# Will this change to a Trainium2 kernel pass its check?

The kernel runs 3 model parts in a row (gemma, jetmoe, whisper) on the 8 cores of one Trainium2 chip. It is written with Tile and Bass and kept as a source tree under src/, which a build step joins into one file. The check builds it, runs it in the instruction-level simulator with the race detector on, and compares the outputs with a reference. The source before the change passes.

## The change

~~~diff
--- a/src/jetmoe/body.py
+++ b/src/jetmoe/body.py
@@ -5,7 +5,7 @@
 from src.common.sync import section, shift_code
 from src.jetmoe.combine import finish_sums, hand_on, send_rows, start_sums
 from src.jetmoe.config import (
-    AHEAD, BATCHES, COMPLETE, DOWN, E, LAST, N_GROUPS, N_PIECES, SEND_BEHIND, SENDS, TB,
+    AHEAD, BATCHES, COMPLETE, DOWN, E, LAST, N_GROUPS, N_PIECES, SEND_BEHIND, SENDS, SHARED_AT, TB,
 )
 from src.jetmoe.dispatch import (
     evacuate_gathered, evacuate_half, evacuate_tile, gather_tile, norm_scales, slot_scales_prepare, sum_squares,
@@ -13,13 +13,12 @@
 )
 from src.jetmoe.down import copy_rows, cut_windows, down_pieces, turn_windows
 from src.jetmoe.overflow import recompute_dense
-from src.jetmoe.plan import LATE
+from src.jetmoe.plan import DOWN_BANKS, LATE
 from src.jetmoe.route import load_slots_in_use, load_window_starts
-from src.jetmoe.routed import (
-    Projection, activate_gate, gate_projection, multiply_up, up_projection_rest, up_projection_start,
-)
+from src.jetmoe.routed import activate_gate, gate_projection, multiply_up, up_projection
 from src.jetmoe.shared import (
-    shared_activate, shared_gather_send, shared_products, shared_rows_exchange, shared_turn, take_shared_rows,
+    shared_activate, shared_down_bank, shared_down_products, shared_gather_send, shared_products, shared_rows_exchange,
+    shared_turn, take_shared_rows,
 )
 LEAP = {DVE: 22, ACT: 160, POOL: 203}
 def preload(k, function):
@@ -48,36 +47,37 @@
     k.hidden += shared_gather_send(k, 1)
 def connect_hidden(k):
     k.hidden_tiles()
-    k.ex_hidden = open_exchange(k, [k.hs_all], 6, 0, "b", patient=False)
+    k.ex_hidden = open_exchange(k, [k.hs_all], 6, 1, "b", patient=False)
 def connect(k, following):
     k.received_tiles(following)
     remote = [k.s_recv, *k.y_recv, k.following]
     k.ex = open_exchange(k, remote, SENDS, 1, "a", patient=False)
 def shared_expert(k):
     play(k, "load_slots", STAGES)
-def gate_section(k, p):
+def gate_up_section(k, p):
     nc = k.nc
-    with section(k.tc, "gate") as done:
+    with section(k.tc, "gate_up") as done:
         k.shape_reg = nc.tensor.shape_register(0)
         nc.tensor.move_shape([k.shape_reg], [[(1, k.n_slots)]])
         shared_activate(k, TB - 1, p)
         gate_projection(k, p)
         activate_gate(k, p)
-        used = [k.hsT[-1], k.hs_last, k.sg_last, k.rstd, k.c.ident, k.sg, k.hT, k.rs_wide, k.pick, k.slot_rstd, *k.bank]
-        done(p.tile3, 4, *used, *k.ring.read())
-def up_start_section(k, p):
-    with section(k.tc, "up_start") as done:
-        p.up = Projection(k, p, 1)
-        up_projection_start(k, p)
-        done(p.started, 1, k.hT, *k.bank, *k.ring.read())
-def up_section(k, p):
-    with section(k.tc, "up") as done:
-        up_projection_rest(k, p)
+        up_projection(k, p)
+        multiply_up(k, p)
+        used = [k.hsT[-1], k.hs_last, k.sg_last, k.rstd, k.c.ident, k.rs_wide, k.pick, k.slot_rstd]
+        done(p.tile3, 4, *used, k.hid, *k.bank, *k.ring.read())
+        done(p.upped, N_BANKS, k.sg, k.hT)
+def down_start_section(k, p):
+    with section(k.tc, "down_start") as done:
+        p.down = Reader(k.ring, k.nc.tensor, p, 2 * N_PIECES, len(DOWN), P, spent=p.spent)
+        down_pieces(k, p, range(SHARED_AT))
+        k.nc.tensor.wait_ge(p.upped, N_BANKS)
+        for b in range(TB):
+            shared_down_products(k, p, b)
         take_shared_rows(k, p)
-        multiply_up(k, p)
-        done(p.sent, TB, k.s_send, k.hs_all, k.wsd)
-        done(p.summed, TB, k.hid, k.c.zeros, *k.bank, *k.ring.read())
-        done(p.upped, N_BANKS, k.sg, k.hT)
+        done(p.sent, TB, k.s_send, k.hs_all, k.wsd, *(shared_down_bank(k, b) for b in range(2)))
+        summing = [k.bank[b] for b, (first, _) in enumerate(DOWN_BANKS) if first < DOWN[0][3]]
+        done(p.summed, TB, k.hid, *summing, *k.ring.read())
 def down_section(k, p):
     with section(k.tc, "down") as done:
         for i, groups in enumerate(BATCHES):
@@ -85,8 +85,7 @@
         done(p.rows[N_GROUPS - 1], 2, k.yw, k.c.ident, k.hid, *k.bank)
         for n, i in enumerate(k.ring.last_pieces()):
             done(p.spent, n + 1, k.ring.slots[i % k.ring.n])
-        p.down = Reader(k.ring, k.nc.tensor, p, 2 * N_PIECES, len(DOWN), P, spent=p.spent)
-        down_pieces(k, p, range(0, COMPLETE[0] + 2))
+        down_pieces(k, p, range(SHARED_AT, COMPLETE[0] + 2))
         turn_windows(k, p, 0)
         turn_windows(k, p, 1)
         down_pieces(k, p, range(COMPLETE[0] + 2, len(DOWN)))
@@ -101,13 +100,12 @@
         k.nc.gpsimd.wait_ge(k.ring.freed, SEND_BEHIND)
 def routed_expert(k):
     p = k.p
-    gate_section(k, p)
+    gate_up_section(k, p)
     k.hidden += shared_gather_send(k, 2)
     load_window_starts(k)
-    up_start_section(k, p)
     for arrival in k.hidden:
         k.ex_hidden.arrive(arrival)
-    up_section(k, p)
+    down_start_section(k, p)
     k.free("hs_all")
 def overflow_check(k):
     flag = k.nc.values_load(k.flag[:], min_val=0, max_val=N_CORES * E + E)
@@ -115,6 +113,7 @@
         recompute_dense(k)
 def down_and_sums(k, between):
     shared_rows_exchange(k)
+    k.ex_hidden.settle()
     written = {DVE: k.hid, ACT: k.s_send, POOL: k.rstd}
     shift_code(k.nc, {which: (n, written[which]) for which, n in LEAP.items()})
     down_section(k, k.p)
--- a/src/jetmoe/config.py
+++ b/src/jetmoe/config.py
@@ -21,7 +21,7 @@
 N_PIECES = ND * F // PIECE
 BLOCKS_PER_PIECE = PIECE // P
 RING = 12
-UP_START = 11
+SHARED_AT = 4
 BANKWISE = 3
 GROUPS = ((0, 6), (6, 4), (10, 3), (13, 3))
 N_GROUPS = len(GROUPS)
--- a/src/jetmoe/layer.py
+++ b/src/jetmoe/layer.py
@@ -57,6 +57,6 @@
         return self.tile(name + "_last" * (i == LAST), f"{name}{i}", [P, 2, batch_width(i)])
 class Pipeline(Signals):
     def __init__(self, k):
-        names = ("started", "tile3", "scales", "gated", "silu", "scaled", "upped", "filled", "summed", "taken", "sent", "spent")
+        names = ("tile3", "scales", "gated", "silu", "scaled", "upped", "filled", "summed", "sent", "spent")
         super().__init__(k.sems, *names, **dict.fromkeys(("full", "cut", "turned", "rows"), N_GROUPS))
 
--- a/src/jetmoe/routed.py
+++ b/src/jetmoe/routed.py
@@ -3,10 +3,10 @@
 from src.common.ring import Reader, Sums, spans
 from src.common.sync import in_turn
 from src.jetmoe.config import (
-    BANKWISE, BLOCKS_PER_PIECE, CAP, ND, NF, N_PIECES, PER_BANK, STRIDE, TB, UP_START,
+    BANKWISE, BLOCKS_PER_PIECE, CAP, ND, NF, N_PIECES, PER_BANK, STRIDE, TB,
 )
 from src.jetmoe.dispatch import slot_scales
-from src.jetmoe.shared import shared_down_products, shared_turn
+from src.jetmoe.shared import shared_turn
 def slots_matmul(k, out, lhsT, rhs, first, **how):
     if not first:
         out, rhs = (ap.shape_from_register(k.shape_reg) for ap in (out, rhs))
@@ -23,8 +23,7 @@
             before.pop((j, f), lambda: None)()
             start, last = j == 0 and sums.opens(f), j == ND - 1
             mm = slots_matmul(k, sums[f], piece[:, ts(at, P)], k.hT[:, j, :], j == 0, start=start, stop=last)
-            sems = [p.started] if (self.phase, j, f) == (1, 0, 0) else []
-            self.reader.took(i, mm, *sems, *[p.filled] * (last and sums.completes(f)))
+            self.reader.took(i, mm, *[p.filled] * (last and sums.completes(f)))
         assert not before
 def hidden_sums(k):
     return Sums(k.bank, spans(NF, PER_BANK), CAP, STRIDE)
@@ -42,22 +41,11 @@
     projection.run(rows(3, 5, range(last)))
     wait(p.scales, 2)
     projection.run(rows(3, 5, (last,)) + rows(5, ND, range(NF)))
-def up_projection_start(k, p):
+def up_projection(k, p):
     wait = k.nc.tensor.wait_ge
     freed = {(0, PER_BANK * b): lambda b=b: wait(p.gated, b + 1) for b in range(N_BANKS)}
     order = [(j, f) for first, n in hidden_sums(k).spans for j in range(BANKWISE) for f in range(first, first + n)]
-    p.up.run(order + [(j, f) for j in range(BANKWISE, UP_START) for f in range(NF)], freed)
-def up_projection_rest(k, p):
-    for b in range(TB):
-        j = UP_START + b
-        p.up.run([(j, f) for f in range(NF - 1)])
-        if b:
-            k.nc.tensor.wait_ge(p.sent, b)
-        p.up.run([(j, NF - 1)])
-        shared_down_products(k, p, b)
-    j = UP_START + TB
-    p.up.run([(j, f) for f in range(NF)], {(j, NF - 1): lambda: k.nc.tensor.wait_ge(p.sent, TB)})
-    p.up.run([(j, f) for j in range(UP_START + TB + 1, ND) for f in range(NF)])
+    Projection(k, p, 1).run(order + [(j, f) for j in range(BANKWISE, ND) for f in range(NF)], freed)
 def activate_gate(k, p):
     sums, nc = hidden_sums(k), k.nc
     def scale(dst, src):
--- a/src/jetmoe/shared.py
+++ b/src/jetmoe/shared.py
@@ -45,30 +45,27 @@
     nj, tokens, mine = P // 16, slice(*HIDDEN[n]), k.hsT[n]
     return [
         k.ex_hidden.everyone(
-            k.hs_all[:, js, tokens], src, "R (j i) f -> S (R i) j f", sizes={"j": js.stop - js.start}, tracked=False,
-            later=True,
+            k.hs_all[:, js, tokens], src, "R (j i) f -> S (R i) j f", sizes={"j": js.stop - js.start}, later=True,
         )
         for src, js in ((mine[:, 0, :], slice(0, nj)), (mine[0:FSB, 1, :], slice(nj, FSJ)))
     ]
-def shared_down_place(k):
-    return k.bank[N_BANKS - 1][:, 512 - DSL : 512]
+def shared_down_bank(k, b):
+    return k.bank[N_BANKS - 2 + b % 2]
+def shared_down_place(k, b):
+    return shared_down_bank(k, b)[:, ts(b // 2, DSL)]
 def shared_down_products(k, p, b):
+    if b >= 2:
+        k.nc.tensor.wait_ge(p.sent, b - 1)
     for j in range(FSJ):
         mm = k.nc.tensor.matmul(
-            shared_down_place(k), k.hs_all[:, j, ts(b, P)], k.wsd[:, j, :],
-            start=False, stop=j == FSJ - 1, skip_group_check=True,
+            shared_down_place(k, b), k.hs_all[:, j, ts(b, P)], k.wsd[:, j, :],
+            start=j == 0, stop=j == FSJ - 1, skip_group_check=True,
         )
         p(mm, *[p.summed] * (j == FSJ - 1))
 def take_shared_rows(k, p):
-    nc = k.nc
     for b in range(TB):
-        nc.scalar.wait_ge(p.summed, b + 1)
-        copy = take(nc, ACT, k.s_send[:, b, :], shared_down_place(k))
-        if b < TB - 1:
-            copy.then_inc(p.taken, 1)
-            nc.scalar.wait_ge(p.taken, b + 1)
-            copy = nc.scalar.activation(shared_down_place(k), k.c.zero_columns(DSL), AF.Copy)
-        copy.then_inc(p.sent, 1)
+        k.nc.scalar.wait_ge(p.summed, b + 1)
+        take(k.nc, ACT, k.s_send[:, b, :], shared_down_place(k, b)).then_inc(p.sent, 1)
 def shared_rows_exchange(k):
     rows = k.s_recv[:].rearrange("m (r f) -> m r f", r=N_CORES)
     k.ex.everyone(rows, k.s_send[:], rearrange="R (S i) b f -> S (i b) R f")
~~~

## Review

The change merges the gate and up sections, moves the shared down products into a new section down_start on two PSUM banks, and makes the hidden exchange tracked. What does src/jetmoe/body.py hold around these sections, in order?

~~~text
$ cat -n src/jetmoe/body.py | sed -n '1,80p'
1	from src.common.exchange import open_exchange
2	from src.common.hw import ACT, AF, DVE, N_BANKS, N_CORES, P, POOL
3	from src.common.order import play
4	from src.common.ring import Reader
5	from src.common.sync import section, shift_code
6	from src.jetmoe.combine import finish_sums, hand_on, send_rows, start_sums
7	from src.jetmoe.config import (
8	    AHEAD, BATCHES, COMPLETE, DOWN, E, LAST, N_GROUPS, N_PIECES, SEND_BEHIND, SENDS, TB,
9	)
10	from src.jetmoe.dispatch import (
11	    evacuate_gathered, evacuate_half, evacuate_tile, gather_tile, norm_scales, slot_scales_prepare, sum_squares,
12	    transpose_tile,
13	)
14	from src.jetmoe.down import copy_rows, cut_windows, down_pieces, turn_windows
15	from src.jetmoe.overflow import recompute_dense
16	from src.jetmoe.plan import LATE
17	from src.jetmoe.route import load_slots_in_use, load_window_starts
18	from src.jetmoe.routed import (
19	    Projection, activate_gate, gate_projection, multiply_up, up_projection_rest, up_projection_start,
20	)
21	from src.jetmoe.shared import (
22	    shared_activate, shared_gather_send, shared_products, shared_rows_exchange, shared_turn, take_shared_rows,
23	)
24	LEAP = {DVE: 22, ACT: 160, POOL: 203}
25	def preload(k, function):
26	    k.nc.scalar.preload_act_table(dict(silu=AF.Silu)[function])
27	STAGES = dict(
28	    preload=preload, squares=sum_squares, transpose=transpose_tile, gather=gather_tile, take=evacuate_tile, half=evacuate_half,
29	    norms=norm_scales, prepare_scales=slot_scales_prepare, gathered=evacuate_gathered,
30	    products=shared_products, activate=shared_activate, turn=shared_turn, load_slots=load_slots_in_use,
31	)
32	def early_tiles(k, step):
33	    order = (
34	        "squares:0 transpose:0 gather:0 take:0",
35	        "transpose:1 gather:1 half:1:0:act half:1:1:dve squares:1 preload:silu",
36	        "products:0",
37	        """norms:0:2 products:1 activate:0 activate:1 squares:2 transpose:2 gather:2 take:2 norms:2:3 products:2
38	        turn:0 turn:1 activate:2""",
39	    )
40	    play(k, order[step], STAGES)
41	    if step == TB - 1:
42	        k.hidden = shared_gather_send(k, 0)
43	def last_tile(k):
44	    order = """
45	        squares:3 transpose:3 gather:3 half:3:0:dve norms:3:4 half:3:1:dve turn:2 products:3 gathered prepare_scales
46	    """
47	    play(k, order, STAGES)
48	    k.hidden += shared_gather_send(k, 1)
49	def connect_hidden(k):
50	    k.hidden_tiles()
51	    k.ex_hidden = open_exchange(k, [k.hs_all], 6, 0, "b", patient=False)
52	def connect(k, following):
53	    k.received_tiles(following)
54	    remote = [k.s_recv, *k.y_recv, k.following]
55	    k.ex = open_exchange(k, remote, SENDS, 1, "a", patient=False)
56	def shared_expert(k):
57	    play(k, "load_slots", STAGES)
58	def gate_section(k, p):
59	    nc = k.nc
60	    with section(k.tc, "gate") as done:
61	        k.shape_reg = nc.tensor.shape_register(0)
62	        nc.tensor.move_shape([k.shape_reg], [[(1, k.n_slots)]])
63	        shared_activate(k, TB - 1, p)
64	        gate_projection(k, p)
65	        activate_gate(k, p)
66	        used = [k.hsT[-1], k.hs_last, k.sg_last, k.rstd, k.c.ident, k.sg, k.hT, k.rs_wide, k.pick, k.slot_rstd, *k.bank]
67	        done(p.tile3, 4, *used, *k.ring.read())
68	def up_start_section(k, p):
69	    with section(k.tc, "up_start") as done:
70	        p.up = Projection(k, p, 1)
71	        up_projection_start(k, p)
72	        done(p.started, 1, k.hT, *k.bank, *k.ring.read())
73	def up_section(k, p):
74	    with section(k.tc, "up") as done:
75	        up_projection_rest(k, p)
76	        take_shared_rows(k, p)
77	        multiply_up(k, p)
78	        done(p.sent, TB, k.s_send, k.hs_all, k.wsd)
79	        done(p.summed, TB, k.hid, k.c.zeros, *k.bank, *k.ring.read())
80	        done(p.upped, N_BANKS, k.sg, k.hT)
~~~

Those lines show three sections, gate, up_start and up, the middle one ending in done on started with all banks. What follows in down_section, routed_expert and down_and_sums, and in what order?

~~~text
$ cat -n src/jetmoe/body.py | sed -n '80,150p'
80	        done(p.upped, N_BANKS, k.sg, k.hT)
81	def down_section(k, p):
82	    with section(k.tc, "down") as done:
83	        for i, groups in enumerate(BATCHES):
84	            done(p.rows[groups[-1]], 2, k.y_send[i])
85	        done(p.rows[N_GROUPS - 1], 2, k.yw, k.c.ident, k.hid, *k.bank)
86	        for n, i in enumerate(k.ring.last_pieces()):
87	            done(p.spent, n + 1, k.ring.slots[i % k.ring.n])
88	        p.down = Reader(k.ring, k.nc.tensor, p, 2 * N_PIECES, len(DOWN), P, spent=p.spent)
89	        down_pieces(k, p, range(0, COMPLETE[0] + 2))
90	        turn_windows(k, p, 0)
91	        turn_windows(k, p, 1)
92	        down_pieces(k, p, range(COMPLETE[0] + 2, len(DOWN)))
93	        turn_windows(k, p, 2)
94	        turn_windows(k, p, 3)
95	        for which in (DVE, ACT):
96	            for groups in ((0, 1), (2, 3)):
97	                for g in groups:
98	                    cut_windows(k, p, g, which)
99	                for g in groups:
100	                    copy_rows(k, p, g, which)
101	        k.nc.gpsimd.wait_ge(k.ring.freed, SEND_BEHIND)
102	def routed_expert(k):
103	    p = k.p
104	    gate_section(k, p)
105	    k.hidden += shared_gather_send(k, 2)
106	    load_window_starts(k)
107	    up_start_section(k, p)
108	    for arrival in k.hidden:
109	        k.ex_hidden.arrive(arrival)
110	    up_section(k, p)
111	    k.free("hs_all")
112	def overflow_check(k):
113	    flag = k.nc.values_load(k.flag[:], min_val=0, max_val=N_CORES * E + E)
114	    with k.tc.If(flag > 0):
115	        recompute_dense(k)
116	def down_and_sums(k, between):
117	    shared_rows_exchange(k)
118	    written = {DVE: k.hid, ACT: k.s_send, POOL: k.rstd}
119	    shift_code(k.nc, {which: (n, written[which]) for which, n in LEAP.items()})
120	    down_section(k, k.p)
121	    k.free(*(f"slot{i}" for i in range(k.ring.n)))
122	    k.finished_tiles()
123	    k.rows = {i: send_rows(k, i) for i in AHEAD}
124	    k.ex_root = open_exchange(k, k.finished, len(BATCHES), 0, "c")
125	    for i in AHEAD:
126	        for g in BATCHES[i]:
127	            start_sums(k, g)
128	        finish_batch(k, i)
129	        hand_on(k, i)
130	    k.handed = k.copied
131	    between()
132	    for g in BATCHES[LAST]:
133	        start_sums(k, g)
134	    k.rows[LAST] = send_rows(k, LAST)
135	    k.ex_root.meet(*k.finished)
136	    k.ex.settle()
137	    overflow_check(k)
138	def finish_batch(k, i):
139	    k.ex.arrive(k.rows[i])
140	    for g in BATCHES[i]:
141	        finish_sums(k, g)
142	def finish_last(k):
143	    finish_batch(k, LAST)
144	    k.map.let_go()
145	    k.free(*LATE)
~~~

Body.py lines 102-111 give the order gate, send, starts, up_start, arrivals, up, free. This look turns to src/jetmoe/routed.py: how do gate_projection, activate_gate and multiply_up signal and wait on gated, filled, upped and sums of the banks?

~~~text
$ cat -n src/jetmoe/routed.py | sed -n '1,80p'
1	from src.common.hw import AF, ALU, N_BANKS, P, ts
2	from src.common.products import combine
3	from src.common.ring import Reader, Sums, spans
4	from src.common.sync import in_turn
5	from src.jetmoe.config import (
6	    BANKWISE, BLOCKS_PER_PIECE, CAP, ND, NF, N_PIECES, PER_BANK, STRIDE, TB, UP_START,
7	)
8	from src.jetmoe.dispatch import slot_scales
9	from src.jetmoe.shared import shared_down_products, shared_turn
10	def slots_matmul(k, out, lhsT, rhs, first, **how):
11	    if not first:
12	        out, rhs = (ap.shape_from_register(k.shape_reg) for ap in (out, rhs))
13	    return k.nc.tensor.matmul(out, lhsT, rhs, skip_group_check=True, **how)
14	class Projection:
15	    def __init__(self, k, p, phase):
16	        self.k, self.p, self.phase, self.sums = k, p, phase, hidden_sums(k)
17	        self.reader = Reader(k.ring, k.nc.tensor, p, phase * N_PIECES, N_PIECES, P)
18	    def run(self, order, before=()):
19	        k, p, sums, before = self.k, self.p, self.sums, dict(before)
20	        for j, f in order:
21	            i, at = divmod(j * NF + f, BLOCKS_PER_PIECE)
22	            piece = self.reader.piece(i)
23	            before.pop((j, f), lambda: None)()
24	            start, last = j == 0 and sums.opens(f), j == ND - 1
25	            mm = slots_matmul(k, sums[f], piece[:, ts(at, P)], k.hT[:, j, :], j == 0, start=start, stop=last)
26	            sems = [p.started] if (self.phase, j, f) == (1, 0, 0) else []
27	            self.reader.took(i, mm, *sems, *[p.filled] * (last and sums.completes(f)))
28	        assert not before
29	def hidden_sums(k):
30	    return Sums(k.bank, spans(NF, PER_BANK), CAP, STRIDE)
31	def gate_projection(k, p):
32	    last, wait = NF - 1, k.nc.tensor.wait_ge
33	    projection = Projection(k, p, 0)
34	    def rows(first, end, blocks):
35	        return [(j, f) for j in range(first, end) for f in blocks]
36	    projection.run(rows(0, 2, range(last)))
37	    shared_turn(k, TB - 1, p)
38	    projection.run(rows(2, 3, range(last)))
39	    wait(p.tile3, 4)
40	    projection.run(rows(0, 3, (last,)))
41	    slot_scales(k, p, k.bank[N_BANKS - 1][:, STRIDE : STRIDE + CAP])
42	    projection.run(rows(3, 5, range(last)))
43	    wait(p.scales, 2)
44	    projection.run(rows(3, 5, (last,)) + rows(5, ND, range(NF)))
45	def up_projection_start(k, p):
46	    wait = k.nc.tensor.wait_ge
47	    freed = {(0, PER_BANK * b): lambda b=b: wait(p.gated, b + 1) for b in range(N_BANKS)}
48	    order = [(j, f) for first, n in hidden_sums(k).spans for j in range(BANKWISE) for f in range(first, first + n)]
49	    p.up.run(order + [(j, f) for j in range(BANKWISE, UP_START) for f in range(NF)], freed)
50	def up_projection_rest(k, p):
51	    for b in range(TB):
52	        j = UP_START + b
53	        p.up.run([(j, f) for f in range(NF - 1)])
54	        if b:
55	            k.nc.tensor.wait_ge(p.sent, b)
56	        p.up.run([(j, NF - 1)])
57	        shared_down_products(k, p, b)
58	    j = UP_START + TB
59	    p.up.run([(j, f) for f in range(NF)], {(j, NF - 1): lambda: k.nc.tensor.wait_ge(p.sent, TB)})
60	    p.up.run([(j, f) for j in range(UP_START + TB + 1, ND) for f in range(NF)])
61	def activate_gate(k, p):
62	    sums, nc = hidden_sums(k), k.nc
63	    def scale(dst, src):
64	        by_slot = k.slot_rstd[:].rearrange("p (a s) -> p a s", a=1).to_broadcast(list(dst.shape))
65	        return lambda: combine(nc, dst, src, by_slot, ALU.mult)
66	    def silu(values):
67	        return lambda: nc.scalar.activation(values, values, AF.Silu)
68	    gates = [k.sg[:, first : first + n, :] for first, n in sums.spans]
69	    in_turn(p.filled, [(nc.vector, scale(gate, sums.all_of(b)), p.gated) for b, gate in enumerate(gates)])
70	    in_turn(p.gated, [(nc.scalar, silu(gate), p.silu) for gate in gates])
71	    in_turn(p.silu, [(nc.vector, scale(gate, gate), p.scaled) for gate in gates])
72	def multiply_up(k, p):
73	    sums = hidden_sums(k)
74	    k.nc.vector.wait_ge(p.scaled, N_BANKS)
75	    def multiply(b, first, n):
76	        blocks = slice(first, first + n)
77	        return lambda: combine(k.nc, k.hid[:, blocks, :], sums.all_of(b), k.sg[:, blocks, :], ALU.mult)
78	    in_turn(p.filled, [(k.nc.vector, multiply(b, *span), p.upped) for b, span in enumerate(sums.spans)], N_BANKS)
~~~

Routed.py signals filled per bank. This look turns to src/jetmoe/shared.py: how are hsT, hs_all, wsd and s_send filled, read and sent, and what does later mean beside tracked there?

~~~text
$ cat -n src/jetmoe/shared.py | sed -n '1,80p'
1	from src.common.hw import ACT, AF, ALU, BF16, N_BANKS, N_CORES, P, ts
2	from src.common.products import accumulate, take, transpose_all
3	from src.jetmoe.config import DSL, FSA, FSB, FSJ, FSL, HIDDEN, ND, TB
4	def shared_bank(k, b):
5	    return k.bank[(0, 7)[b % 2]]
6	def shared_products(k, b):
7	    out = shared_bank(k, b)[:, 0 : 2 * FSL].rearrange("p (n f) -> p n f", n=2)
8	    k.products.append(accumulate(k.nc, out, [(k.xT[:, j, ts(b, P)], k.ws[:, :, j, :]) for j in range(ND)]))
9	def shared_activate(k, b, p=None):
10	    nc, bank = k.nc, shared_bank(k, b)
11	    rs = k.rstd[:, b : b + 1]
12	    def by_block(ap):
13	        return ap.rearrange("p (i j) -> p j i", j=FSJ)
14	    sg, hs = (k.sg_s, k.hs[b]) if p is None else (k.sg_last, k.hs_last)
15	    act = nc.scalar.activation(sg[:], bank[:, 0:FSL], AF.Silu, scale=rs)
16	    if p is not None:
17	        act.then_inc(p.tile3, 1)
18	        nc.vector.wait_ge(p.tile3, 1)
19	    mult = nc.vector.scalar_tensor_tensor(
20	        hs[:].rearrange("p (j i) -> p j i", j=FSJ), by_block(bank[:, FSL : 2 * FSL]), rs, by_block(sg[:]),
21	        ALU.mult, ALU.mult,
22	    )
23	    if p is not None:
24	        mult.then_inc(p.tile3, 1)
25	def turned_place(k, b):
26	    bank, at = ((7, 0), (7, 2 * P), (0, 0), (7, 0))[b]
27	    return k.bank[bank][:].bitcast(BF16)[:, at : at + 2 * P]
28	def shared_turn(k, b, p=None):
29	    nc, tb, hs = k.nc, turned_place(k, b), k.hs[b] if p is None else k.hs_last
30	    if p is not None:
31	        nc.tensor.wait_ge(p.tile3, 2)
32	    turn = transpose_all(
33	        nc, k.c.ident[:], [(tb[:, 0:P], hs[:, 0:FSA]), (tb[0:FSB, P : 2 * P], hs[:, FSA:FSL])]
34	    )
35	    if p is not None:
36	        turn.then_inc(p.tile3, 1)
37	        nc.scalar.wait_ge(p.tile3, 3)
38	    n = next(n for n, (_, last) in enumerate(HIDDEN) if b * P < last)
39	    mine, at = k.hsT[n], slice(b * P - HIDDEN[n][0], (b + 1) * P - HIDDEN[n][0])
40	    take(nc, ACT, mine[:, 0, at], tb[:, 0:P])
41	    copy = take(nc, ACT, mine[0:FSB, 1, at], tb[0:FSB, P : 2 * P])
42	    if p is not None:
43	        copy.then_inc(p.tile3, 1)
44	def shared_gather_send(k, n):
45	    nj, tokens, mine = P // 16, slice(*HIDDEN[n]), k.hsT[n]
46	    return [
47	        k.ex_hidden.everyone(
48	            k.hs_all[:, js, tokens], src, "R (j i) f -> S (R i) j f", sizes={"j": js.stop - js.start}, tracked=False,
49	            later=True,
50	        )
51	        for src, js in ((mine[:, 0, :], slice(0, nj)), (mine[0:FSB, 1, :], slice(nj, FSJ)))
52	    ]
53	def shared_down_place(k):
54	    return k.bank[N_BANKS - 1][:, 512 - DSL : 512]
55	def shared_down_products(k, p, b):
56	    for j in range(FSJ):
57	        mm = k.nc.tensor.matmul(
58	            shared_down_place(k), k.hs_all[:, j, ts(b, P)], k.wsd[:, j, :],
59	            start=False, stop=j == FSJ - 1, skip_group_check=True,
60	        )
61	        p(mm, *[p.summed] * (j == FSJ - 1))
62	def take_shared_rows(k, p):
63	    nc = k.nc
64	    for b in range(TB):
65	        nc.scalar.wait_ge(p.summed, b + 1)
66	        copy = take(nc, ACT, k.s_send[:, b, :], shared_down_place(k))
67	        if b < TB - 1:
68	            copy.then_inc(p.taken, 1)
69	            nc.scalar.wait_ge(p.taken, b + 1)
70	            copy = nc.scalar.activation(shared_down_place(k), k.c.zero_columns(DSL), AF.Copy)
71	        copy.then_inc(p.sent, 1)
72	def shared_rows_exchange(k):
73	    rows = k.s_recv[:].rearrange("m (r f) -> m r f", r=N_CORES)
74	    k.ex.everyone(rows, k.s_send[:], rearrange="R (S i) b f -> S (i b) R f")
~~~

Shared.py lines 48-49 show tracked and later but do not explain them. Hazards to weigh: PSUM sharing of two banks and down sums, a second start wiping another group's pending bits, ring waits on spent, arrivals before settle. How does src/common/exchange.py use tracked, later and the fourth argument?

~~~text
$ cat -n src/common/exchange.py | sed -n '1,80p'
1	from concourse.kernels.custom_comms import collective
2	from src.common.hw import ALL, ALU, N_CORES, POOL
3	from src.common.topology import arms, increments_to_root
4	RING = 34
5	def open_exchange(k, outs, sends, lanes, stream, patient=True):
6	    program = k.program
7	    n = sends + lanes if program.exchanges else RING
8	    assert sends + lanes <= RING
9	    program.exchanges += 1
10	    block = k.tc.collective(replica_groups=ALL, shared_outs=[o[:] for o in outs], sems=n, stream=stream)
11	    return Exchange(k.tc, block, n - sends - lanes, sends, patient)
12	class Exchange:
13	    def __init__(self, tc, block, spare, sends, patient):
14	        self.tc, self.block, self.patient = tc, block, patient
15	        self.cc = block.__enter__()
16	        slots = list(self.cc.sems)[spare:]
17	        self.arrivals, self.lanes = slots[:sends], slots[sends:]
18	        self.unread = []
19	    def _begin(self, tracked):
20	        lane = None
21	        if tracked:
22	            lane = self.lanes.pop(0)
23	            self.lanes.append(lane)
24	            while self.patient and any(u[0] is lane for u in self.unread):
25	                self._settle_oldest()
26	        return self.arrivals.pop(0), lane
27	    def _sent(self, lane=None, count=0, srcs=()):
28	        if lane is not None:
29	            self.unread.append((lane, count, list(srcs)))
30	        if self.block is not None:
31	            self.block.__exit__(None, None, None)
32	            self.block = None
33	    def meet(self, *outs):
34	        self.cc.wait_entry_barrier(synchronizes=[o[:] for o in outs])
35	        self._sent()
36	    def everyone(self, dst, src, repeat=None, tracked=True, later=False, **pattern):
37	        arrived, lane = self._begin(tracked)
38	        if repeat is not None:
39	            pattern["repeat"] = repeat
40	        inc = self.cc.remote_dma_broadcast_einops(dst, src, remote_sem=arrived, local_sem=lane, **pattern)
41	        self._sent(lane, self.tc.nc.gpsimd.remote_dma_broadcast_local_sem_inc, [src])
42	        if later:
43	            return arrived, inc, dst
44	        self.arrive((arrived, inc, dst))
45	    def gather(self, dst, src):
46	        self.everyone(dst, src, _pattern("R p -> S p R", src))
47	    def gather_rows(self, dst, src):
48	        self.everyone(dst, src, _pattern("R p -> S (R p)", src))
49	    def gather_in_turn(self, dst, src):
50	        self.everyone(dst, src, _pattern("R i -> S (i R)", src))
51	    def scatter(self, dst, src, **how):
52	        return self.everyone(dst, src, rearrange=_pattern("R (S i) -> S i R", src), **how)
53	    def scatter_rows(self, dst, src, **how):
54	        sizes = dict(i=src.shape[0] // N_CORES)
55	        return self.everyone(dst, src, rearrange=_pattern("R (S i) -> S (R i)", src), sizes=sizes, **how)
56	    def scatter_blocks(self, dst, src, **how):
57	        i, blocks = src.shape[0] // N_CORES, src.rearrange("p (c f) -> p c f", c=N_CORES)
58	        return self.everyone(dst, blocks, rearrange="R (S i) c f -> S (c i) R f", sizes=dict(i=i), **how)
59	    def arrive(self, arrival):
60	        slot, inc, dst = arrival
61	        self.cc.wait_inc(slot, inc, acquire=[dst])
62	    def pair(self, moves, beside=()):
63	        arrived, lane = self._begin(True)
64	        share = 16 // len(moves(0))
65	        for core in arms(self.tc, [POOL]):
66	            self.cc.remote_dma_fused(
67	                [
68	                    core.transfer(core.rank ^ flip, range(n * share, (n + 1) * share), pieces, arrived)
69	                    for n, (flip, pieces) in enumerate(moves(core.rank % 2))
70	                ],
71	                local_sem=lane,
72	            )
73	            for issue in beside:
74	                issue(core)
75	        every = [piece for parity in range(2) for _, pieces in moves(parity) for piece in pieces]
76	        self._sent(lane, 16, [src for _, src in every])
77	        self.cc.wait_inc(arrived, 16, acquire=[dst for dst, _ in every])
78	    def to_root(self, parts, everyone=False):
79	        self.in_arms(self.sends_to_root(parts, everyone))
80	        self._sent()
~~~

Exchange.py lines 19-26 show one lane rotating among tracked sends, and with patient False no settling between them; arrive at lines 59-61 acquires the destination. How do settle and the rest consume the lane's increments, and what do they release?

~~~text
$ cat -n src/common/exchange.py | sed -n '80,140p'
80	        self._sent()
81	    def in_arms(self, issue):
82	        for core in arms(self.tc, [POOL]):
83	            issue(core)
84	    def sends_to_root(self, parts, everyone=False):
85	        arrivals = [self._begin(False)[0] for _ in parts]
86	        def issue(core):
87	            for arrived, (slot, src, landing) in zip(arrivals, parts):
88	                if core.rank or everyone:
89	                    how = dict(dma_engine_mask=core.engines_to(0), **core.target(0))
90	                    self.cc.remote_dma(slot(core.rank), src, remote_sem=arrived, local_sem=None, **how)
91	            for arrived, (slot, src, landing) in zip(arrivals, parts):
92	                if not core.rank:
93	                    self.cc.wait_inc(arrived, increments_to_root(everyone), acquire=landing)
94	        return issue
95	    def _settle_oldest(self):
96	        lane = self.unread[0][0]
97	        mine = [u for u in self.unread if u[0] is lane]
98	        self.unread = [u for u in self.unread if u[0] is not lane]
99	        srcs = [src for u in mine for src in u[2]]
100	        self.cc.wait_inc(lane, sum(u[1] for u in mine), acquire_for_writing=srcs, block_collective=True)
101	    def release(self, tile):
102	        while any(src.tensor.name == tile[:].tensor.name for u in self.unread for src in u[2]):
103	            self._settle_oldest()
104	    def settle(self):
105	        while self.unread:
106	            self._settle_oldest()
107	    @property
108	    def last_trigger(self):
109	        return self.cc.last_trigger
110	def _pattern(rows, src):
111	    free = " ".join("abc"[: len(src.shape) - 1])
112	    return f"{rows.replace(' ->', f' {free} ->')} {free}"
113	def sum_over_cores(tc, part, total):
114	    collective(tc, "AllReduce", ALU.add, ALL, ins=[part[:, :]], outs=[total[:, :]])
115	def gather_over_cores(tc, part, whole):
116	    collective(tc, "AllGather", ALU.bypass, ALL, ins=[part[:, :]], outs=[whole[:, :]])
117	def hand_over(exchange, x, rows, cols=slice(None)):
118	    assert rows.shape[0] * N_CORES == x.shape[0]
119	    exchange.gather_rows(x[:, cols], rows)
120	def hand_over_blocks(exchange, x, rows):
121	    i, blocks = x.shape[0] // N_CORES, x.rearrange("p (c f) -> p c f", f=rows.shape[1])
122	    exchange.everyone(blocks, rows, "R (c i) f -> S (R i) c f", sizes=dict(i=i))
~~~

Exchange.py lines 95-106 show that settle waits once for the summed increments of a lane and acquires its sources for writing with block_collective. This look turns to src/jetmoe/plan.py, from which the diff imports DOWN_BANKS: who else lies in the areas of hsT, s_send and hs_all, and what is DOWN_BANKS?

~~~text
$ cat -n src/jetmoe/plan.py | sed -n '1,60p'
1	from src.common.arena import SLOT, area
2	from src.common.hw import ACT, DVE
3	REGIONS = dict(
4	    gates=area("A", 4416, 160),
5	    small=area("H1", 0, 2 * SLOT),
6	    ws=area("D2", 4608, 11264),
7	    hT=area("D0", 4768 + SLOT, 5376),
8	    last=area("C", 2 * SLOT, 1056),
9	    more=area("H2", 4096, 640),
10	    xT=area("D1", 0, 16384),
11	    hsT=area("D1", 16384, 2048),
12	    s_send=area("D2", 2 * SLOT, 2048),
13	    hs_all=area("F", 0, 11264),
14	    next=area("F", 11264, 2560),
15	    s_recv=area("H2", 0, 4096),
16	    y_recv=area("A B", 0, 5120),
17	    y_recv_last=area("A B", 5120, 3072),
18	    near=area("E", 0, 8704),
19	    own=area("H2", 19520, 2560),
20	    own_last=area("H2", 22720, 1536),
21	    sg=area("H2", 4736, 14784),
22	    hid=area("D1", 0, 7392),
23	    yw=area("D1", 7392, 8192),
24	    y_send=area("F G", 13920, 5120),
25	    y_send_last=area("F G", 24576, 3072),
26	    slot0=area("H1", 2 * SLOT, SLOT),
27	    slot1=area("C", 0, SLOT),
28	    slot2=area("C", SLOT, SLOT),
29	    slot3=area("D0", 4768, SLOT),
30	    slot4=area("D3", 0, SLOT),
31	    slot5=area("D3", SLOT, SLOT),
32	    slot6=area("H0", 0, SLOT),
33	    slot7=area("H0", SLOT, SLOT),
34	    slot8=area("H0", 2 * SLOT, SLOT),
35	    slot9=area("D2", 0, SLOT),
36	    slot10=area("D2", SLOT, SLOT),
37	    slot11=area("E", 0, SLOT),
38	    dense=area("C"),
39	    dense_w=area("H1", 2 * SLOT, SLOT),
40	)
41	BANKS = dict(route=6, weigh=7)
42	DOWN_BANKS = ((0, 3), (3, 3), (6, 2), (8, 2), (10, 3), (13, 3))
43	CUT_BANKS = ({DVE: 0, ACT: 1}, {DVE: 2, ACT: 3}, {DVE: 4}, {ACT: 5})
44	TURN_BANKS = ((6, 7), (0, 1), (2, 3), (4, 5))
45	SUM_BANKS = ({DVE: 2, ACT: 3}, {DVE: 6, ACT: 7}, {ACT: 0}, {ACT: 1})
46	LATE_BANKS = (0, 1)
47	LATE, KEPT = ("own", "small", "y_recv_last", "y_send_last"), ("near", "next", "own_last")
~~~

Plan.py line 42 gives six spans in DOWN_BANKS, indexed by bank, and lines 11, 22 and 23 put hsT beyond hid and yw in area D1. This look turns to src/jetmoe/config.py: what are DOWN, COMPLETE, RING, PER_BANK, STRIDE, CAP, DSL, SEND_BEHIND and TB, on which the bank offsets and piece order depend?

~~~text
$ cat -n src/jetmoe/config.py | sed -n '1,70p'
1	from src.common.hw import EIGHT, N_CORES, P
2	T = 512
3	TB = T // P
4	D = 2048
5	ND = D // P
6	E = 8
7	F = 2816
8	NF = F // P
9	FS = 1408
10	FSL = FS // N_CORES
11	FSA, FSB = P, FSL - P
12	OWN = T // N_CORES
13	ROWS = OWN // TB
14	EPS = 1e-5
15	CAP = 168
16	WIN = 32
17	STRIDE = 170
18	PER_BANK = 3
19	UNIT = 2048
20	PIECE = 2 * UNIT
21	N_PIECES = ND * F // PIECE
22	BLOCKS_PER_PIECE = PIECE // P
23	RING = 12
24	UP_START = 11
25	BANKWISE = 3
26	GROUPS = ((0, 6), (6, 4), (10, 3), (13, 3))
27	N_GROUPS = len(GROUPS)
28	BATCHES = ((0,), (1,), (2, 3))
29	AHEAD, LAST = (0, 1), 2
30	IN_SBUF = (2, 4, 6)
31	DOWN = [(r, 2, 0, 10) for r in range(0, 22, 2)] + [(r, min(5, 22 - r), 10, 6) for r in range(0, 22, 5)]
32	COMPLETE = (10, 10, 15, 15)
33	SEND_BEHIND = 2 * N_PIECES + COMPLETE[0] + 1
34	FSJ = FSL // 16
35	HIDDEN = ((0, 2 * P), (2 * P, 3 * P), (3 * P, T))
36	DSL = D // N_CORES
37	SENDS = 1 + len(BATCHES) + 2
38	def batch_columns(i):
39	    first, (last, n) = GROUPS[BATCHES[i][0]][0], GROUPS[BATCHES[i][-1]]
40	    return slice(first * P, (last + n) * P)
41	def batch_width(i):
42	    return batch_columns(i).stop - batch_columns(i).start
43	def in_batch(g):
44	    i = next(i for i, groups in enumerate(BATCHES) if g in groups)
45	    return i, GROUPS[g][0] * P - batch_columns(i).start
46	def input_shard_spec() -> dict[str, tuple]:
47	    return {
48	        "w_gate": (EIGHT, None, None),
49	        "w_up": (EIGHT, None, None),
50	        "w_down": (EIGHT, None, None),
51	        "w_sg": (None, EIGHT),
52	        "w_su": (None, EIGHT),
53	        "w_sd": (None, EIGHT),
54	    }
~~~

Config.py line 31 makes the first eleven pieces cover columns 0-9, and plan.py puts those in banks 0-3. This look turns to src/jetmoe/down.py: which bank does each down piece write, what does it wait for first, and when does it use hid and the ring's spent semaphore?

~~~text
$ cat -n src/jetmoe/down.py | sed -n '1,80p'
1	import concourse.bass as bass
2	from src.common.hw import ACT, BF16, DVE, N_CORES, P, engine, ts
3	from src.common.products import take
4	from src.common.ring import Sums
5	from src.jetmoe.config import CAP, COMPLETE, DOWN, GROUPS, NF, N_GROUPS, PER_BANK, STRIDE, WIN, in_batch
6	from src.jetmoe.plan import CUT_BANKS, DOWN_BANKS, TURN_BANKS
7	from src.jetmoe.routed import slots_matmul
8	def down_sums(k):
9	    return Sums(k.bank, DOWN_BANKS, CAP, STRIDE)
10	def down_order(n):
11	    _, rows, col, cols = DOWN[n]
12	    groups = [GROUPS[g] for g in range(N_GROUPS) if COMPLETE[g] == n]
13	    spans = [range(first - col, first - col + count) for first, count in groups] or [range(cols)]
14	    return [(a, c) for span in spans for a in range(rows) for c in span]
15	def down_pieces(k, p, pieces):
16	    seen, sums = 0, down_sums(k)
17	    for n in pieces:
18	        row, _, col, cols = DOWN[n]
19	        piece = p.down.piece(n)
20	        ends = {sum(GROUPS[g]) - 1: p.full[g] for g in range(N_GROUPS) if COMPLETE[g] == n}
21	        for a, c in down_order(n):
22	            fb, blk = row + a, col + c
23	            need = max(sums.find(blk)[0], fb // PER_BANK) + 1
24	            if n <= COMPLETE[0] and need > seen:
25	                k.nc.tensor.wait_ge(p.upped, need)
26	                seen = need
27	            w, start, last = piece[:, ts(a * cols + c, P)], fb == 0 and sums.opens(blk), fb == NF - 1
28	            mm = slots_matmul(k, sums[blk], w, k.hid[:, fb, :], fb == 0, start=start, stop=last)
29	            p.down.took(n, mm, *([ends[blk]] if last and blk in ends else ()))
30	def cut_windows(k, p, g, which):
31	    if which not in CUT_BANKS[g]:
32	        return
33	    b, sums = CUT_BANKS[g][which], down_sums(k)
34	    at, n = DOWN_BANKS[b]
35	    engine(k.nc, which).wait_ge(p.full[g], 1)
36	    for c in range(N_CORES):
37	        src = sums.all_of(b)[:, :, bass.ds(k.start_of[c], WIN)].rearrange("p a (u r) -> p a u r", u=2)
38	        last = take(k.nc, which, k.yw[:, at : at + n, :, c, :], src)
39	    last.then_inc(p.cut[g], 1)
40	def turn_windows(k, p, g):
41	    nc = k.nc
42	    first, n = GROUPS[g]
43	    nc.tensor.wait_ge(p.cut[g], len(CUT_BANKS[g]))
44	    if g and TURN_BANKS[g] == TURN_BANKS[g - 1]:
45	        nc.tensor.wait_ge(p.rows[g - 1], 2)
46	    for u, b in enumerate(TURN_BANKS[g]):
47	        tb = k.bank[b][:].bitcast(BF16)
48	        for a in range(n):
49	            mm = nc.tensor.transpose(tb[:, ts(a, P)], k.yw[:, first + a, u].rearrange("p s r -> p (s r)"), k.c.ident[:])
50	            p(mm, *[p.turned[g]] * (a == n - 1))
51	def copy_rows(k, p, g, which):
52	    _, n = GROUPS[g]
53	    u = (DVE, ACT).index(which)
54	    engine(k.nc, which).wait_ge(p.turned[g], u + 1)
55	    i, at = in_batch(g)
56	    src, dst = k.bank[TURN_BANKS[g][u]][:].bitcast(BF16)[:, 0 : n * P], k.y_send[i][:, u, at : at + n * P]
57	    take(k.nc, which, dst, src).then_inc(p.rows[g], 1)
~~~

Down.py lines 18-29 wait on upped per bank; with plan.py line 44, down.py also shows group 0's turns writing banks 6 and 7 after cut. How does src/common/ring.py account for pieces, freed and spent, and does read() return pieces or slots?

~~~text
$ cat -n src/common/ring.py | sed -n '1,80p'
1	from math import prod
2	from typing import NamedTuple
3	from src.common.sync import section
4	class Piece(NamedTuple):
5	    src: object
6	    shape: tuple
7	class Ring:
8	    def __init__(self, program, n, pieces):
9	        self.tc, self.nc, sems = program.tc, program.nc, program.sems
10	        self.fed, self.freed, self.issued = sems.ring("fed", n), sems.get("freed"), sems.get("issued")
11	        self.n, self.pieces, self.slots = n, list(pieces), {}
12	        self.used = {}
13	    def feed(self, name, numbers, after=None):
14	        sync = self.nc.sync
15	        with section(self.tc, name, after) as done:
16	            done(self.issued, 1, *(self.slots[slot] for slot in sorted({i % self.n for i in numbers})))
17	            sync.sem_inc(self.issued, 1)
18	            for i in numbers:
19	                if i >= self.n:
20	                    sync.wait_ge(self.freed, i - self.n + 1)
21	                src, shape = self.pieces[i]
22	                sync.dma_start(out=self._place(i, shape), in_=src).then_inc(self.fed[i % self.n], 16)
23	    def _place(self, i, shape):
24	        dst = self.slots[i % self.n][:, 0 : prod(shape)]
25	        return dst.rearrange("p (a d) -> p a d", a=shape[0]) if len(shape) == 2 else dst
26	    def wait(self, engine, i):
27	        engine.wait_ge(self.fed[i % self.n], 16 * (i // self.n + 1))
28	    def piece(self, i):
29	        self.used[i % self.n] = self.slots[i % self.n]
30	        return self.slots[i % self.n]
31	    def read(self):
32	        used, self.used = list(self.used.values()), {}
33	        return used
34	    def has_later(self, i):
35	        return i + self.n < len(self.pieces)
36	    def last_pieces(self):
37	        return [i for i in range(len(self.pieces)) if not self.has_later(i)]
38	class Sums:
39	    def __init__(self, banks, spans, width, stride):
40	        self.banks, self.spans, self.width, self.stride = banks, spans, width, stride
41	    def find(self, n):
42	        return next((b, n - first) for b, (first, count) in enumerate(self.spans) if first <= n < first + count)
43	    def opens(self, n):
44	        return self.find(n)[1] == 0
45	    def completes(self, n):
46	        b, place = self.find(n)
47	        return place == self.spans[b][1] - 1
48	    def __getitem__(self, n):
49	        b, place = self.find(n)
50	        return self.banks[b][:, place * self.stride : place * self.stride + self.width]
51	    def all_of(self, b):
52	        columns = self.banks[b][:, 0 : self.spans[b][1] * self.stride]
53	        return columns.rearrange("p (a s) -> p a s", s=self.stride)[:, :, 0 : self.width]
54	def spans(count, per_bank):
55	    return [(first, min(per_bank, count - first)) for first in range(0, count, per_bank)]
56	class Reader:
57	    def __init__(self, ring, engine, signal, first, pieces, block, spent=None):
58	        self.ring, self.engine, self.signal, self.first, self.spent = ring, engine, signal, first, spent
59	        self.left = [prod(ring.pieces[first + n].shape) // block for n in range(pieces)]
60	        self.waited = 0
61	    def piece(self, n):
62	        while self.waited <= n:
63	            self.ring.wait(self.engine, self.first + self.waited)
64	            self.waited += 1
65	        return self.ring.piece(self.first + n)
66	    def took(self, n, instruction, *sems):
67	        self.left[n] -= 1
68	        if self.left[n] == 0:
69	            sems = [*sems, self.ring.freed]
70	            if self.spent is not None and not self.ring.has_later(self.first + n):
71	                sems.append(self.spent)
72	        self.signal(instruction, *sems)
~~~

Ring.py lines 34-37 and 66-72 show pieces 26 to 37 alone raise spent, since 22 plus 4 plus 12 reaches 38. Ring writes past the first 12 pieces wait on freed. This look turns to src/common/sync.py: what do section, done, in_turn and Signals make of the semaphore and the tiles named in done?

~~~text
$ cat -n src/common/sync.py | sed -n '1,80p'
1	from contextlib import contextmanager
2	from concourse import mybir
3	from src.common.hw import SP, engine
4	class Semaphores:
5	    def __init__(self, tc):
6	        self.tc, self.held = tc, {}
7	    def get(self, name):
8	        if name not in self.held:
9	            self.held[name] = self.tc.alloc_semaphore(name)
10	        return self.held[name]
11	    def ring(self, name, n):
12	        return [self.get(f"{name}{i}") for i in range(n)]
13	    def engines(self, *names):
14	        return [self.get(f"by_{name}") for name in names]
15	@contextmanager
16	def section(tc, name, after=None):
17	    listed = {}
18	    def done(sem, value, *tiles):
19	        listed.setdefault((sem, value), []).extend(tile[:] for tile in tiles)
20	    with tc.tile_critical(name=name, done=listed) as inner:
21	        if after is not None:
22	            start_after(tc, inner, after)
23	        yield done
24	def start_after(tc, instruction, earlier, reason="(no reason given)"):
25	    info = mybir.DependencyInfo(mybir.DependencyClass.Sync, mybir.DependencyReason.DATA)
26	    tc.add_manual_dep(instruction, earlier.ins.name, info, reason=reason)
27	def no_wait(tc, later, earlier, reason):
28	    tc.declare_no_dep(later.ins, earlier.ins, reason=reason)
29	def shift_code(nc, nops):
30	    for which, (n, tile) in nops.items():
31	        waiter = engine(nc, which)
32	        for _ in range(n):
33	            waiter.keepalive_nop([waiter.lower_ap(tile[:])])
34	def look_back(nc, *spent, on=SP):
35	    waiter = engine(nc, on)
36	    waiter.keepalive_nop([waiter.lower_ap(tile[:]) for tile in spent])
37	def in_turn(completed, jobs, first=0):
38	    for n, (on, issue, sem) in enumerate(jobs):
39	        on.wait_ge(completed, first + n + 1)
40	        issue().then_inc(sem, 1)
41	class Signals:
42	    def __init__(self, sems, *names, **rings):
43	        self.owed = []
44	        for name in names:
45	            setattr(self, name, sems.get(name))
46	        for name, n in rings.items():
47	            setattr(self, name, sems.ring(name, n))
48	    def __call__(self, instruction, *sems):
49	        queue = [*self.owed, *sems]
50	        if queue:
51	            instruction.then_inc(queue[0], 1)
52	        self.owed = queue[1:]
~~~

Sync.py defers surplus increments as owed. Bank, count, lane and order hazards have been followed through the lines read; entry barriers and the scheduler's freedom remain only likely harmless. Does the changed kernel pass the check?

## Verdict

1. The change merges gate and up, moves the shared down products behind four down pieces, into banks 6 and 7, and tracks the six hidden sends on one lane.
2. Banks: one corner of bank 7 was zeroed between uses. Now the products wait for upped 8, so multiply_up has read banks 6 and 7. Pieces 0-3 write columns 0-9, in banks 0-3 (config.py line 31, plan.py line 42). A start for b=2 or 3 waits for sent b-1, so the earlier half of that bank is copied. Turns into banks 6 and 7 follow sent 4, listed in done, and cut[0].
3. hid: down.py lines 22-26 wait for upped per block, and multiply_up raises it after writing; the early tile3 count matters little.
4. Counts: tile3 reaches 4, upped 8, summed and sent 4. Pieces 26-37 raise spent, since ring.py line 34 excludes 22-25, so 12 remain for down. The owed freed of the last up block is paid by the first down matmul; piece 22 needs freed 11 only.
5. Sends: hsT lies beyond hid and yw in area D1 (plan.py lines 11, 22 and 23). The settle waits for all six sends and precedes the tc.If of body.py line 114.
6. The heaviest risk, a PSUM start wiping live sums, is closed by step 2. Scheduling stays open, likely harmless.

Forecast: passes.

## The check

~~~text
tile_stack_gemma_jetmoe_whisper_b.py: 50 modules, 3218 lines
Relative error of output 0 in the simulator: 8.000e-03
Relative error of output 1 in the simulator: 9.048e-03
Relative error of output 2 in the simulator: 1.020e-02
1 passed
~~~

## What the pass rests on

The check passed, with relative errors of 8.000e-03, 9.048e-03 and 1.020e-02. The safety rests most on the wait for upped in down_start, since gate_up lists the banks under tile3 at 4, which is reached before multiply_up reads them. If just that wait is taken away, does the race detector report the shared products against multiply_up on bank 6 or 7?

The wait for upped at N_BANKS in down_start_section keeps the shared down products, which open banks 6 and 7 with start, behind multiply_up, which reads the up sums there on DVE. The four down pieces before it wait for upped 4 at most, and gate_up lists the banks as done at tile3 4, so Tile should add no wait that covers the reads. Without the wait, the PE writes of banks 6 and 7 and the DVE reads of multiply_up have no order, and the race detector should stop the run.

~~~diff
--- a/src/jetmoe/body.py
+++ b/src/jetmoe/body.py
@@ -71,7 +71,6 @@
     with section(k.tc, "down_start") as done:
         p.down = Reader(k.ring, k.nc.tensor, p, 2 * N_PIECES, len(DOWN), P, spent=p.spent)
         down_pieces(k, p, range(SHARED_AT))
-        k.nc.tensor.wait_ge(p.upped, N_BANKS)
         for b in range(TB):
             shared_down_products(k, p, b)
         take_shared_rows(k, p)
~~~

The build succeeds and the run stops with a RaceCondition of the race detector, between a shared down matmul on PE into bank 6 or 7 and the multiply_up read of that bank on DVE.

~~~text
tile_stack_gemma_jetmoe_whisper_b.py: 50 modules, 3217 lines
E   concourse.bass_interp.WorkerRaceCondition: Worker process crashed during simulation: 1 (exit code 1), 3 (exit code 1), 4 (exit code 1)
E   Worker 1 raised bass_rust.PsumBankConflict: PSUM bank conflict (core 0): PE WRITE(jetmoe_held_113_4299) and the earlier DVE READ(jetmoe_held_113_4299) both use PSUM bank 6, partitions 0-31, and nothing orders them: the earlier instruction is DVE instruction #286 and engine PE is only synchronized with DVE instructions through #283. Two engines may not access one 2048-byte PSUM bank within the same 32-partition quadrant at the same time, reads included and whether or not their bytes overlap (here partitions 0-127 on DVE and 0-127 on PE): the bank is one single-ported RAM per partition and the hardware does not arbitrate. On trn2 the NEFF runs to completion and NRT reports TRAINIUM_NC_ERROR_TYPE_PSUM_COLLISION (NRT_EXEC_COMPLETED_WITH_ERR, code 1004), a colliding read can return corrupted data and a colliding Activation or DVE write is mostly dropped; measured for every pairing of a PE write, an Activation read or write and a DVE read or write in one block, clean across quadrants and across banks. Order the two with a semaphore wait, or put them on different banks. (neuron-cc's sch
E   Prior Instruction I-5620 : DVE TensorTensor wait:S[filled]>=15 out=[dt.bfloat16@jetmoe_hid_4792_set+3024:[[3696, 128], [1, 504]]] in=[dt.float32@jetmoe_held_113_4299_set:[[512, 128], [170, 3], [1, 168]], dt.float32@jetmoe_sg_4791_set+3024:[[3696, 128], [1, 504]]] op=AluOpType.mult  update:S[upped]++1 layer=timed_kernel
E   Current Instruction I-5739 :  PE Matmult wait:S[DMAHOSTGEN2_88]>=16 out=[dt.float32@jetmoe_held_113_4299_set:[[512, 128], [1, 256]]] in=[dt.bfloat16@jetmoe_wsd_3454_set:[[2816, 128], [1, 256]], dt.bfloat16@jetmoe_hs_all_4401_set:[[5632, 128], [1, 128]]] start_tensor_calc=True stop_tensor_calc=False tile_size=(128, 128) tile_position=(0, 0)  layer=timed_kernel
E   Prior READ AP: PhysicalAccessPattern(ap=[[512, 128], [170, 3], [1, 168]], offset=0, dtype=dt.float32, dynamic_ap_info=None, memref='jetmoe_held_113_4299', memsetref='jetmoe_held_113_4299_set', shape_register=None, bass_ap=None)
E   Current WRITE AP: PhysicalAccessPattern(ap=[[512, 128], [1, 256]], offset=0, dtype=dt.float32, dynamic_ap_info=None, memref='jetmoe_held_113_4299', memsetref='jetmoe_held_113_4299_set', shape_register=None, bass_ap=None)
E   Prior Instruction Traceback:
E     File "test_sim_stack_gemma_jetmoe_whisper_b.py", line 1161, in test_tile_stack_gemma_jetmoe_whisper_b
E       _rtest()
E     File "test_sim_stack_gemma_jetmoe_whisper_b.py", line 867, in test_tile_stack_gemma_jetmoe_whisper_b
E       _ret = tile_stack_gemma_jetmoe_whisper_b_kernel(tc, ins, outs)
E     File "src/main.py:11, in tile_stack_gemma_jetmoe_whisper_b_kernel
E       schedule__schedule(common_program__Program(tc, ins, outs, sbuf, psum))
E     File "src/schedule.py:47, in schedule__schedule
E       jetmoe_body__routed_expert(moe)
E     File "src/jetmoe/body.py:102, in jetmoe_body__routed_expert
E       jetmoe_body__gate_up_section(k, p)
E     File "src/jetmoe/body.py:66, in jetmoe_body__gate_up_section
E       jetmoe_routed__multiply_up(k, p)
E     File "src/jetmoe/routed.py:66, in jetmoe_routed__multiply_up
E       common_sync__in_turn(p.filled, [(k.nc.vector, multiply(b, *span), p.upped) for b, span in enumerate(sums.spans)], common_hw__N_BANKS)
E     File "src/common/sync.py:40, in common_sync__in_turn
E       issue().then_inc(sem, 1)
E     File "src/jetmoe/routed.py:65, in <lambda>
E       return lambda: common_products__combine(k.nc, k.hid[:, blocks, :], sums.all_of(b), k.sg[:, blocks, :], common_hw__ALU.mult)
E     File "src/common/products.py:40, in common_products__combine
E       return nc.vector.tensor_tensor(out=dst, in0=a, in1=b, op=op)
E   Current Instruction Traceback:
E     File "test_sim_stack_gemma_jetmoe_whisper_b.py", line 1161, in test_tile_stack_gemma_jetmoe_whisper_b
E       _rtest()
E     File "test_sim_stack_gemma_jetmoe_whisper_b.py", line 867, in test_tile_stack_gemma_jetmoe_whisper_b
E       _ret = tile_stack_gemma_jetmoe_whisper_b_kernel(tc, ins, outs)
E     File "src/main.py:11, in tile_stack_gemma_jetmoe_whisper_b_kernel
E       schedule__schedule(common_program__Program(tc, ins, outs, sbuf, psum))
E     File "src/schedule.py:47, in schedule__schedule
E       jetmoe_body__routed_expert(moe)
E     File "src/jetmoe/body.py:107, in jetmoe_body__routed_expert
E       jetmoe_body__down_start_section(k, p)
E     File "src/jetmoe/body.py:75, in jetmoe_body__down_start_section
E       jetmoe_shared__shared_down_products(k, p, b)
E     File "src/jetmoe/shared.py:60, in jetmoe_shared__shared_down_products
E       mm = k.nc.tensor.matmul(
E   (The other workers' errors are in this exception's `raised`, and on stderr.)
1 failed
~~~

## Why

In src/jetmoe/body.py, down_start_section makes the tensor engine wait for upped to reach N_BANKS before shared_down_products opens banks 6 and 7; multiply_up raises upped with each DVE multiply that reads a bank. The four down pieces before that wait ask for upped 4 at most. With just that wait removed, Worker 1 raised PsumBankConflict: the PE write and the earlier DVE read used bank 6, and PE was synchronized with DVE only through #283, the read being #286. The runs do not isolate the sent waits, the tracked sends or the settle.

In the versions that passed, shared down products were ordered with multiply_up's read of their bank, before it through filled or after it through upped; in the failing one, nothing ordered the two on bank 6.

Read before the verdict: src/jetmoe/body.py:1-80, src/jetmoe/body.py:80-150, src/jetmoe/routed.py:1-80, src/jetmoe/shared.py:1-80, src/common/exchange.py:1-80, src/common/exchange.py:80-140, src/jetmoe/plan.py:1-60, src/jetmoe/config.py:1-70, src/jetmoe/down.py:1-80, src/common/ring.py:1-80, src/common/sync.py:1-80.
